# Will this change to a Trainium2 kernel pass its check?

The kernel runs 3 model parts in a row (swinl, fnetl, tinyllama) on the 8 cores of one Trainium2 chip. It is written with Tile and Bass and kept as a source tree under src/, which a build step joins into one file. The check builds it, runs it in the instruction-level simulator with the race detector on, and compares the outputs with a reference. The source before the change passes.

## The change

~~~diff
--- a/src/common/gather.py
+++ b/src/common/gather.py
@@ -20,5 +20,5 @@
         g.wait_ge(sent, n * mask.bit_count())
         g.sem_inc(got, total)
     k.at[name] = got, total
-    k.at[name + "_own"] = k.sp_side.load(pieces(0), *after)
+    k.at[name + "_own"] = k.pool_side.load(pieces(0))
 
--- a/src/schedule.py
+++ b/src/schedule.py
@@ -87,46 +87,49 @@
     mlp.down(k, "c", (0, 2, 4), (k.dve, k.act))
     for i in range(3):
         mlp.send(k, "c", i)
-    mlp.up(k, "d", (6, 7))
+    mlp.up(k, "d", (6, 7, 0))
     k.dve.wait(k.at["y0_zero"])
     mlp.finish(k, "c", 0, ((64, 128),))
-    k.stream.until("w_up30", k.at["y0c1"])
+    k.stream.until("w_gate0", k.at["y0c1"])
     fourier.residual(k)
     mlp.down(k, "d", (6, 2), (k.act, k.act))
     warm(k, 6, 5, hot)
     fourier.positions(k, 0, 5, k.dve)
     fourier.positions(k, 1, 6, k.act)
     ln_mid.send(k, "e", k.at["xg1"])
-    for i in range(3):
-        mlp.send(k, "d", i)
     fourier.channels(k)
     first_norm.run(k)
     warm(k, 4, 7, hot)
-    mlp.up(k, "e", (6, 7))
+    mlp.up(k, "e", (6, 7, 0))
     first_norm.send(k, 2, 1)
-    k.stream.until("w_gate2", k.at["x1b"])
+    k.stream.until("w_up31", k.at["x1b"])
     warm(k, 6, 7, hot)
     rows.transpose(k, 2, "x1g2", (2, 3))
     first_norm.send(k, 0, 2, k.at["x1g2_1"])
+    warm(k, 3, 7, hot)
     mlp2.up(k, 2, 3, (0, 1, 6, 5))
     mlp2.down(k, 2, 2, 4, (k.dve, k.act))
-    k.stream.until("w_up33", k.at["part2_2"])
+    k.stream.until("w_gate3", k.at["part2_2"])
     mlp.down(k, "e", (6, 2), (k.act, k.act))
     for a in range(2):
         rows.transpose(k, a, "x1g0", (2, 3))
-    for i in range(2):
-        mlp.send(k, "e", i, k.at["red2_2"])
+    for batch, n in (("d", 3), ("e", 2)):
+        for i in range(n):
+            mlp.send(k, batch, i, k.at["red2_2"])
     mlp2.add_parts(k, (2,), (0, 1))
     warm(k, 6, 7, hot)
     k.at["y1c_own"] = mlp2.second_norm(k, t["y1c"][:], 1)
     rows.send(k, "y1c", t["y1g"], t["y1c"], 2, 1, k.at["y1c_own"])
+    k.stream.until("w_up33", k.at["y1c_own"])
     mlp2.up(k, 0, 2, (6, 7))
     for a in range(2):
         mlp2.down(k, a, 0, (6, 2)[a], (k.act, k.act))
         mlp2.send(k, a, k.at["y1c_1"])
     k.stream.until("w_dn3_3", k.at["y1c_1"], k.at["xT1_1"], *(k.at[f"red{b}_sent"] for b in ("c0", "c1", "c2", "e0", "e1")))
     inputs.gain(k)
+    warm(k, 4, 7, hot)
     inputs.transposed(k)
+    warm(k, 3, 6, hot)
     inputs.scale(k)
     gate_up.matmuls(k, 0, {3: lambda: mlp.finish(k, "d", 6, ((32, 64), (64, 80)), k.at["y0_read"]), 7: lambda: rest_rows(k)})
     gate_up.silu(k, 0)
--- a/src/swinl/ln_mid.py
+++ b/src/swinl/ln_mid.py
@@ -40,6 +40,10 @@
     k.give([a], 2)
     k.give([b], 3)
 def send(k, batch, *after):
-    src, dst = k.t["h2" + batch][:].rearrange("p k c -> p (k c)"), k.t[f"h2{batch}g"][:].rearrange("p r k c -> p r (k c)")
-    k.exchange.send(f"h2{batch}g", dst, src, k.at["h2" + batch], *after, repeat="R p c -> S p R c")
+    src, dst, marks = k.t["h2" + batch], k.t[f"h2{batch}g"], k.at["h2" + batch]
+    parts = ((0, 3, marks[:1]), (3, 6, marks[1:])) if batch == "c" else ((0, 6, marks),)
+    for i, (lo, hi, ready) in enumerate(parts):
+        out = dst[:, :, lo:hi, :].rearrange("p r k c -> p r (k c)")
+        k.exchange.send(f"h2{batch}g{i}", out, src[:, lo:hi, :].rearrange("p k c -> p (k c)"), ready, *after, repeat="R p c -> S p R c")
+    k.at[f"h2{batch}g"] = [k.at[f"h2{batch}g{i}"] for i in range(len(parts))]
 
--- a/src/swinl/mlp.py
+++ b/src/swinl/mlp.py
@@ -6,20 +6,28 @@
 def up(k, batch, banks):
     nc, t = k.nc, k.t
     lo, hi = BATCHES[batch]
-    blocks = hi - lo
+    blocks, arrivals = hi - lo, k.at[f"h2{batch}g"]
     w = t["w_up1"][:].rearrange("p k (c m) -> p k m c", m=HIDDEN_TILES)
-    k.pe.wait(k.at[f"h2{batch}g"], k.at["w_up1"])
-    for m in range(HIDDEN_TILES):
-        b = banks[m % len(banks)]
-        k.take(b)
-        out = k.arena.bank(b)[:, : 128 * blocks]
-        for kt in range(6):
-            inst = nc.tensor.matmul(out, lhsT=w[:, kt, m, :], rhs=t[f"h2{batch}g"][:, :, kt, :], start=kt == 0, stop=kt == 5)
-        k.act.wait(k.pe.mark(inst))
-        dst = t["hid" + batch][:, m].rearrange("p a (r b) -> p r a b", b=16)
-        src = out.rearrange("p (r a b) -> p r a b", a=blocks, b=16)
-        k.at[f"hid{batch}{m}"] = k.act.mark(nc.scalar.activation(dst, src, ACT.Gelu_apprx_tanh, bias=col(k, "b_up", m)))
-        k.give([k.at[f"hid{batch}{m}"]], b)
+    k.pe.wait(k.at["w_up1"])
+    step = 6 // len(arrivals)
+    outs, last = [], {}
+    for i, arrived in enumerate(arrivals):
+        for m in range(HIDDEN_TILES):
+            if i == 0:
+                k.take(banks[m])
+                outs.append(k.arena.bank(banks[m])[:, : 128 * blocks])
+            k.pe.wait(arrived)
+            for kt in range(step * i, step * i + step):
+                last[m] = nc.tensor.matmul(outs[m], lhsT=w[:, kt, m, :], rhs=t[f"h2{batch}g"][:, :, kt, :], start=kt == 0, stop=kt == 5)
+            if i == len(arrivals) - 1:
+                gelu(k, batch, m, outs[m], k.pe.mark(last[m]), banks[m])
+def gelu(k, batch, m, out, ready, bank):
+    blocks = BATCHES[batch][1] - BATCHES[batch][0]
+    k.act.wait(ready)
+    dst = k.t["hid" + batch][:, m].rearrange("p a (r b) -> p r a b", b=16)
+    src = out.rearrange("p (r a b) -> p r a b", a=blocks, b=16)
+    k.at[f"hid{batch}{m}"] = k.act.mark(k.nc.scalar.activation(dst, src, ACT.Gelu_apprx_tanh, bias=col(k, "b_up", m)))
+    k.give([k.at[f"hid{batch}{m}"]], bank)
 def down(k, batch, banks, lanes):
     nc, t = k.nc, k.t
     k.pe.wait(k.at["w_dn1"], *(k.at[f"hid{batch}{m}"] for m in range(HIDDEN_TILES)))
~~~

## Review

The diff moves the own-row load in src/common/gather.py from k.sp_side to k.pool_side and drops its after-waits, splits the h2c exchange in two, and reorders sends and streams in src/schedule.py. Which lines of src/schedule.py stand before the changed schedule?

~~~text
$ cat -n src/schedule.py | sed -n '1,80p'
1	from src.common import consts
2	from src.common.kernel import Kernel
3	from src.common.types import ACT
4	from src.common.warm import warm
5	from src.fnetl import first_norm, fourier
6	from src.fnetl import loads as fnetl_loads
7	from src.fnetl import mlp as mlp2
8	from src.fnetl import plan as plan2
9	from src.fnetl import rows, tables
10	from src.tinyllama import down, gate_up, inputs
11	from src.tinyllama import loads as tiny_loads
12	from src.tinyllama import plan as plan3
13	from src.swinl import attention, ln_in, ln_mid
14	from src.swinl import loads as swinl_loads
15	from src.swinl import mix, mlp, oproj, plan
16	def run(tc, ins, outs):
17	    k = Kernel(tc, ins)
18	    for p in (consts.PLAN, plan.PLAN, plan2.PLAN, plan3.PLAN):
19	        k.put(p)
20	    done = {}
21	    with tc.tile_critical(name="stack", done=done):
22	        body(k)
23	        arrived = {"y0ng": ("y0ng", "y0ng_own"), "xg": ("xg0", "xg1"), "y1g": ("y1c_0", "y1c_1", "y1r", "y1r_own"), **{f"y2g{n}": (f"y2g_{n}",) for n in range(4)}}
24	        k.close(done, {t: [k.at[m] for m in marks] for t, marks in arrived.items()})
25	    stores(k, outs)
26	def stores(k, outs):
27	    t, (y0, y1, y2) = k.t, outs
28	    for out, rows in (
29	        (y0[640:, :].rearrange("(g p) c -> p g c", p=128), t["xg"][:]),
30	        (y0[:640, :].rearrange("(g p) c -> p g c", p=128), t["y0ng"][:]),
31	        (y1.rearrange("(a p) c -> p a c", p=128), t["y1g"][:]),
32	        *((y2[:, 512 * n : 512 * n + 512], t[f"y2g{n}"][32:, :]) for n in range(4)),
33	    ):
34	        k.nc.sync.dma_start(out=out, in_=rows, cond=k.rank == 0)
35	def body(k):
36	    nc, t = k.nc, k.t
37	    for loads in (swinl_loads.stream(k), fnetl_loads.stream(k), tiny_loads.stream_gate_up(k), tiny_loads.stream_down(k)):
38	        k.stream.add(loads)
39	    nc.scalar.preload_act_table(ACT.Exp)
40	    swinl_loads.small(k)
41	    k.stream.until("w_v")
42	    k.rank = nc.sync.partition_id()
43	    swinl_loads.small_late(k)
44	    consts.first(k)
45	    k.pe.wait(k.at["ident"])
46	    warm(k, 46, 7, t["ident"], 128)
47	    ln_in.normalize(k)
48	    ln_in.columns(k)
49	    warm(k, 8, 7, t["ident"], 128)
50	    consts.reversal(k)
51	    k.at["v_ones"] = k.pool.mark(nc.gpsimd.memset(t["v"][:, :, :, 32:33], 1.0))
52	    nc.gpsimd.remote_dma_hostgen_rebase()
53	    ln_in.transposed(k)
54	    k.stream.until("w_o", k.at["hT5"])
55	    fnetl_loads.small(k)
56	    tiny_loads.small(k)
57	    k.stream.until("cos_d0")
58	    consts.windows(k)
59	    k.exchange.send("x_got", t["x_got"][:], t["xw"][:], k.at["x0"], k.at["x1"], k.at["w_v"], rearrange="R (S b) h f -> S (R b) h f")
60	    fnetl_loads.tables(k)
61	    k.at["y0_zero"] = k.pool.mark(nc.gpsimd.memset(t["y0"][:], 0.0))
62	    attention.run(k)
63	    nc.scalar.preload_act_table(ACT.Gelu_apprx_tanh)
64	    k.stream.until("sin_d0", k.at["mix2"])
65	    oproj.begin(k)
66	    mix.transpose(k, 0, 7)
67	    mix.transpose(k, 1, 4)
68	    oproj.add(k, 0)
69	    mix.transpose(k, 2, 5)
70	    oproj.add(k, 1)
71	    oproj.add(k, 2)
72	    ln_in.more_columns(k)
73	    tables.spread(k, (2, 3, 5, 6))
74	    k.pe.wait(k.at["w_up1"])
75	    hot = t["w_up1"][:].rearrange("p k c -> p (k c)")[:, :512]
76	    warm(k, 4, 7, hot)
77	    ln_mid.normalize(k)
78	    ln_mid.transposed(k)
79	    ln_mid.send(k, "c")
80	    consts.pairs(k)
~~~

Lines 79 to 80 of src/schedule.py send batch c before consts.pairs; the d sends come later. What is the rest of body, and which calls between line 80 and the end use banks 0, 6 or 7 or follow the moved sends?

~~~text
$ cat -n src/schedule.py | sed -n '80,159p'
80	    consts.pairs(k)
81	    fnetl_loads.bias_row(k, k.at["x1_1"])
82	    ln_mid.send(k, "d", k.at["h2cg"])
83	    k.stream.until("sin_d1", k.at["h2cg"])
84	    tables.transpose(k)
85	    warm(k, 14, 7, hot)
86	    mlp.up(k, "c", (4, 5, 6))
87	    mlp.down(k, "c", (0, 2, 4), (k.dve, k.act))
88	    for i in range(3):
89	        mlp.send(k, "c", i)
90	    mlp.up(k, "d", (6, 7))
91	    k.dve.wait(k.at["y0_zero"])
92	    mlp.finish(k, "c", 0, ((64, 128),))
93	    k.stream.until("w_up30", k.at["y0c1"])
94	    fourier.residual(k)
95	    mlp.down(k, "d", (6, 2), (k.act, k.act))
96	    warm(k, 6, 5, hot)
97	    fourier.positions(k, 0, 5, k.dve)
98	    fourier.positions(k, 1, 6, k.act)
99	    ln_mid.send(k, "e", k.at["xg1"])
100	    for i in range(3):
101	        mlp.send(k, "d", i)
102	    fourier.channels(k)
103	    first_norm.run(k)
104	    warm(k, 4, 7, hot)
105	    mlp.up(k, "e", (6, 7))
106	    first_norm.send(k, 2, 1)
107	    k.stream.until("w_gate2", k.at["x1b"])
108	    warm(k, 6, 7, hot)
109	    rows.transpose(k, 2, "x1g2", (2, 3))
110	    first_norm.send(k, 0, 2, k.at["x1g2_1"])
111	    mlp2.up(k, 2, 3, (0, 1, 6, 5))
112	    mlp2.down(k, 2, 2, 4, (k.dve, k.act))
113	    k.stream.until("w_up33", k.at["part2_2"])
114	    mlp.down(k, "e", (6, 2), (k.act, k.act))
115	    for a in range(2):
116	        rows.transpose(k, a, "x1g0", (2, 3))
117	    for i in range(2):
118	        mlp.send(k, "e", i, k.at["red2_2"])
119	    mlp2.add_parts(k, (2,), (0, 1))
120	    warm(k, 6, 7, hot)
121	    k.at["y1c_own"] = mlp2.second_norm(k, t["y1c"][:], 1)
122	    rows.send(k, "y1c", t["y1g"], t["y1c"], 2, 1, k.at["y1c_own"])
123	    mlp2.up(k, 0, 2, (6, 7))
124	    for a in range(2):
125	        mlp2.down(k, a, 0, (6, 2)[a], (k.act, k.act))
126	        mlp2.send(k, a, k.at["y1c_1"])
127	    k.stream.until("w_dn3_3", k.at["y1c_1"], k.at["xT1_1"], *(k.at[f"red{b}_sent"] for b in ("c0", "c1", "c2", "e0", "e1")))
128	    inputs.gain(k)
129	    inputs.transposed(k)
130	    inputs.scale(k)
131	    gate_up.matmuls(k, 0, {3: lambda: mlp.finish(k, "d", 6, ((32, 64), (64, 80)), k.at["y0_read"]), 7: lambda: rest_rows(k)})
132	    gate_up.silu(k, 0)
133	    gate_up.matmuls(k, 1, {2: lambda: mlp2.add_parts(k, (0, 1), (6, 7)), 6: lambda: rest_norm(k), 9: lambda: gate_up.transpose(k, 0)})
134	    gate_up.silu(k, 1)
135	    down.first_half(k)
136	    gate_up.transpose(k, 1)
137	    down.second_half(k)
138	    down.finish(k)
139	def rest_rows(k):
140	    mlp.finish(k, "e", 6, ((0, 32),), k.at["y0_read"])
141	    mlp.send_rest(k, k.at["y0d1"], k.at["y0e1"])
142	def rest_norm(k):
143	    done = mlp2.second_norm(k, k.t["y1r"][:], 7)
144	    rows.send_rank0(k, "y1r", k.t["y1g"], k.t["y1r"], 2, done)
~~~

In src/common/gather.py, which queue, semaphores and waits does the gather use, and in what order do the own load and the remote sends stand?

~~~text
$ cat -n src/common/gather.py | sed -n '1,40p'
1	from concourse.libnrt import ArmIdentity
2	from concourse.replica_groups import CoreAddress, get_dma_mask_from_physical, logical_to_physical_core_id
3	def route(arm):
4	    phys = logical_to_physical_core_id(arm.logical - arm.logical % 8, arm.node_id_4)
5	    to = CoreAddress.from_physical(phys)
6	    return to.pnc, to.rid, get_dma_mask_from_physical(arm.pa.phys, phys)
7	def to_rank0(k, name, pieces, *after):
8	    got, sent = k.tc.alloc_semaphore(f"{name}_got", fresh=True), k.tc.alloc_semaphore(f"{name}_sent")
9	    n, g = len(pieces(0)), k.nc.gpsimd
10	    chip = [ArmIdentity(i, n=512) for i in range(8)]
11	    total = n * sum(route(arm)[2].bit_count() for arm in chip if arm.logical % 8)
12	    k.pool.wait(*after)
13	    for arm in g.switch_core_id():
14	        rank = arm.logical % 8
15	        if rank == 0:
16	            continue
17	        pid, rid, mask = route(arm)
18	        for dst, src in pieces(rank):
19	            g.remote_dma(dst, src, remote_sem=got, local_sem=sent, pid=pid, routing_id=rid, dma_engine_mask=mask)
20	        g.wait_ge(sent, n * mask.bit_count())
21	        g.sem_inc(got, total)
22	    k.at[name] = got, total
23	    k.at[name + "_own"] = k.sp_side.load(pieces(0), *after)
~~~

Line 12 of src/common/gather.py has the pool wait on the after marks, and line 23 gives the same marks to sp_side.load; mlp.finish is called for batch c at src/schedule.py line 92, for d at line 131 and for e at line 140. Where are pool_side, sp_side, to_rank0, the _own marks, the h2 marks, the red marks and the exchange object set and read in src?

~~~text
$ grep -rnE 'pool_side|sp_side|to_rank0|_own|"h2|h2\{|"red|red\{|k\.exchange|self\.exchange|hid\{|"hid' src
src/swinl/mix.py:13:    k.exchange.send(f"mix_got{m}", t["mix_got"][:, m], t["mix"][:, m], k.at[f"mix{m}"], rearrange="R (S b) i c -> S (R b) i c")
src/swinl/ln_mid.py:36:            src, dst = [b[:, j, 16 * lo : 16 * hi] for b in banks], t["h2" + batch]
src/swinl/ln_mid.py:39:        k.at["h2" + batch] = [a, b]
src/swinl/ln_mid.py:43:    src, dst = k.t["h2" + batch][:].rearrange("p k c -> p (k c)"), k.t[f"h2{batch}g"][:].rearrange("p r k c -> p r (k c)")
src/swinl/ln_mid.py:44:    k.exchange.send(f"h2{batch}g", dst, src, k.at["h2" + batch], *after, repeat="R p c -> S p R c")
src/swinl/mlp.py:1:from src.common.gather import to_rank0
src/swinl/mlp.py:11:    k.pe.wait(k.at[f"h2{batch}g"], k.at["w_up1"])
src/swinl/mlp.py:17:            inst = nc.tensor.matmul(out, lhsT=w[:, kt, m, :], rhs=t[f"h2{batch}g"][:, :, kt, :], start=kt == 0, stop=kt == 5)
src/swinl/mlp.py:19:        dst = t["hid" + batch][:, m].rearrange("p a (r b) -> p r a b", b=16)
src/swinl/mlp.py:21:        k.at[f"hid{batch}{m}"] = k.act.mark(nc.scalar.activation(dst, src, ACT.Gelu_apprx_tanh, bias=col(k, "b_up", m)))
src/swinl/mlp.py:22:        k.give([k.at[f"hid{batch}{m}"]], b)
src/swinl/mlp.py:25:    k.pe.wait(k.at["w_dn1"], *(k.at[f"hid{batch}{m}"] for m in range(HIDDEN_TILES)))
src/swinl/mlp.py:33:                inst = nc.tensor.matmul(out, lhsT=t["hid" + batch][:, m, i, :], rhs=t["w_dn1"][:, m, 384 * n : 384 * n + 384], start=m == 0, stop=m == 2)
src/swinl/mlp.py:39:    dst, src = (k.t[name + batch][:, i, :] for name in ("red", "part"))
src/swinl/mlp.py:40:    k.exchange.send(f"red{batch}{i}", dst, src, k.at[f"part{batch}{i}"], *after, rearrange="R (S b) f -> S (R b) f")
src/swinl/mlp.py:49:            k.pe.wait(k.at[f"red{batch}{g - lo}"])
src/swinl/mlp.py:51:            inst = nc.tensor.matmul(out, lhsT=t["wsel"][:, at : at + 128], rhs=t["red" + batch][:, g - lo, c], start=False, stop=g == hi - 1)
src/swinl/mlp.py:58:            k.exchange.send(f"xg{n}", t["xg"][:, :, c], t["y0"][80:128, c], done, repeat="R (a b) f -> S (R b) a f", sizes={"a": 3})
src/swinl/mlp.py:61:    to_rank0(k, "y0ng", rows, *after)
src/swinl/plan.py:37:    ("h2c", "x2", 6144, [128, 6, 48], BF16),
src/swinl/plan.py:38:    ("h2d", "x2", 6720, [128, 6, 48], BF16),
src/swinl/plan.py:39:    ("h2e", "x2", 7296, [128, 6, 32], BF16),
src/swinl/plan.py:40:    ("h2cg", "w_l3", 45056, [128, 8, 6, 48], BF16),
src/swinl/plan.py:41:    ("hidc", "w_l3", 49664, [128, 3, 3, 128], BF16),
src/swinl/plan.py:43:    ("redc", "w_l3", 56576, [128, 3, 768], BF16),
src/swinl/plan.py:44:    ("h2eg", "w_l3", 61184, [128, 8, 6, 32], BF16),
src/swinl/plan.py:45:    ("hide", "w_l3", 64256, [128, 3, 2, 128], BF16),
src/swinl/plan.py:47:    ("h2dg", "w_in", 0, [128, 8, 6, 48], BF16),
src/swinl/plan.py:48:    ("hidd", "w_in", 4608, [128, 3, 3, 128], BF16),
src/swinl/plan.py:50:    ("redd", "w_in", 11520, [128, 3, 768], BF16),
src/swinl/plan.py:51:    ("rede", "w_in", 16128, [128, 2, 768], BF16),
src/swinl/loads.py:27:    k.at["colb"] = k.sp_side.load(k.late_cols + flat)
src/schedule.py:23:        arrived = {"y0ng": ("y0ng", "y0ng_own"), "xg": ("xg0", "xg1"), "y1g": ("y1c_0", "y1c_1", "y1r", "y1r_own"), **{f"y2g{n}": (f"y2g_{n}",) for n in range(4)}}
src/schedule.py:59:    k.exchange.send("x_got", t["x_got"][:], t["xw"][:], k.at["x0"], k.at["x1"], k.at["w_v"], rearrange="R (S b) h f -> S (R b) h f")
src/schedule.py:82:    ln_mid.send(k, "d", k.at["h2cg"])
src/schedule.py:83:    k.stream.until("sin_d1", k.at["h2cg"])
src/schedule.py:118:        mlp.send(k, "e", i, k.at["red2_2"])
src/schedule.py:121:    k.at["y1c_own"] = mlp2.second_norm(k, t["y1c"][:], 1)
src/schedule.py:122:    rows.send(k, "y1c", t["y1g"], t["y1c"], 2, 1, k.at["y1c_own"])
src/schedule.py:127:    k.stream.until("w_dn3_3", k.at["y1c_1"], k.at["xT1_1"], *(k.at[f"red{b}_sent"] for b in ("c0", "c1", "c2", "e0", "e1")))
(80 lines in all)
~~~

In src/swinl/mlp.py, what do send, send_rest, finish and down wait for, and which tiles and banks do they write?

~~~text
$ cat -n src/swinl/mlp.py | sed -n '1,75p'
1	from src.common.gather import to_rank0
2	from src.common.lanes import copy
3	from src.common.types import ACT, OP
4	from src.swinl.config import BATCHES, HIDDEN_TILES
5	from src.swinl.ln_in import col
6	def up(k, batch, banks):
7	    nc, t = k.nc, k.t
8	    lo, hi = BATCHES[batch]
9	    blocks = hi - lo
10	    w = t["w_up1"][:].rearrange("p k (c m) -> p k m c", m=HIDDEN_TILES)
11	    k.pe.wait(k.at[f"h2{batch}g"], k.at["w_up1"])
12	    for m in range(HIDDEN_TILES):
13	        b = banks[m % len(banks)]
14	        k.take(b)
15	        out = k.arena.bank(b)[:, : 128 * blocks]
16	        for kt in range(6):
17	            inst = nc.tensor.matmul(out, lhsT=w[:, kt, m, :], rhs=t[f"h2{batch}g"][:, :, kt, :], start=kt == 0, stop=kt == 5)
18	        k.act.wait(k.pe.mark(inst))
19	        dst = t["hid" + batch][:, m].rearrange("p a (r b) -> p r a b", b=16)
20	        src = out.rearrange("p (r a b) -> p r a b", a=blocks, b=16)
21	        k.at[f"hid{batch}{m}"] = k.act.mark(nc.scalar.activation(dst, src, ACT.Gelu_apprx_tanh, bias=col(k, "b_up", m)))
22	        k.give([k.at[f"hid{batch}{m}"]], b)
23	def down(k, batch, banks, lanes):
24	    nc, t = k.nc, k.t
25	    k.pe.wait(k.at["w_dn1"], *(k.at[f"hid{batch}{m}"] for m in range(HIDDEN_TILES)))
26	    lo, hi = BATCHES[batch]
27	    for i in range(hi - lo):
28	        done, b0 = [], banks[i % len(banks)]
29	        k.take(b0, b0 + 1)
30	        for n, lane in enumerate(lanes):
31	            out = k.arena.bank(b0 + n)[:, :384]
32	            for m in range(HIDDEN_TILES):
33	                inst = nc.tensor.matmul(out, lhsT=t["hid" + batch][:, m, i, :], rhs=t["w_dn1"][:, m, 384 * n : 384 * n + 384], start=m == 0, stop=m == 2)
34	            lane.wait(k.pe.mark(inst))
35	            done.append(copy(k, lane, t["part" + batch][:, i, 384 * n : 384 * n + 384], out))
36	            k.give([done[n]], b0 + n)
37	        k.at[f"part{batch}{i}"] = done
38	def send(k, batch, i, *after):
39	    dst, src = (k.t[name + batch][:, i, :] for name in ("red", "part"))
40	    k.exchange.send(f"red{batch}{i}", dst, src, k.at[f"part{batch}{i}"], *after, rearrange="R (S b) f -> S (R b) f")
41	def finish(k, batch, b0, rows, *after):
42	    nc, t = k.nc, k.t
43	    lo, hi = BATCHES[batch]
44	    k.take(b0, b0 + 1)
45	    for n in range(2):
46	        c, out = slice(384 * n, 384 * n + 384), k.arena.bank(b0 + n)[:, :384]
47	        nc.tensor.matmul(out, lhsT=t["ones"][:], rhs=t["b_dn1"][:, c], start=True, stop=False)
48	        for g in range(lo, hi):
49	            k.pe.wait(k.at[f"red{batch}{g - lo}"])
50	            at = 128 - 16 * g
51	            inst = nc.tensor.matmul(out, lhsT=t["wsel"][:, at : at + 128], rhs=t["red" + batch][:, g - lo, c], start=False, stop=g == hi - 1)
52	        k.dve.wait(k.pe.mark(inst), k.at["x1s1"], *after)
53	        for r0, r1 in rows:
54	            done = k.dve.mark(nc.vector.tensor_tensor(out=t["y0"][r0:r1, c], in0=out[r0:r1, :], in1=t["x1"][r0:r1, c], op=OP.add))
55	        k.give([done], b0 + n)
56	        k.at[f"y0{batch}{n}"] = done
57	        if batch == "c":
58	            k.exchange.send(f"xg{n}", t["xg"][:, :, c], t["y0"][80:128, c], done, repeat="R (a b) f -> S (R b) a f", sizes={"a": 3})
59	def send_rest(k, *after):
60	    rows = lambda r: [(k.t["y0ng"][16 * r : 16 * r + 16, g, :], k.t["y0"][16 * g : 16 * g + 16, :]) for g in range(5)]
61	    to_rank0(k, "y0ng", rows, *after)
~~~

In src/common/kernel.py, how are the lanes and the side queues set, what do take and give do, and which bank bookkeeping applies when the same bank is taken twice?

~~~text
$ cat -n src/common/kernel.py | sed -n '1,80p'
1	from src.common.arena import Arena
2	from src.common.exchange import Exchange
3	from src.common.lanes import Lane
4	from src.common.stream import Side, Stream
5	class Kernel:
6	    def __init__(self, tc, ins):
7	        self.tc, self.nc, self.ins = tc, tc.nc, ins
8	        nc = tc.nc
9	        self.pe, self.act, self.dve = Lane(tc, nc.tensor, "pe"), Lane(tc, nc.scalar, "act"), Lane(tc, nc.vector, "dve")
10	        self.pool, self.sp = Lane(tc, nc.gpsimd, "pool"), Lane(tc, nc.sync, "sp")
11	        self.arena = Arena(nc)
12	        self.t, self.at, self.sent = {}, {}, []
13	        self.bank_free = {b: () for b in range(8)}
14	        self.stream, self.exchange = Stream(self), Exchange(self)
15	        self.act_side, self.pool_side, self.sp_side = Side(self, self.act, "aside"), Side(self, self.pool, "pside"), Side(self, self.sp, "sside")
16	    def put(self, plan):
17	        for name, zone, offset, shape, dtype in plan:
18	            self.t[name] = self.arena.put(name, zone, offset, shape, dtype)
19	    def take(self, *banks):
20	        for b in banks:
21	            self.pe.wait(*self.bank_free[b])
22	    def give(self, marks, *banks):
23	        for b in banks:
24	            self.bank_free[b] = tuple(marks)
25	    def close(self, done, early):
26	        for sem, n in self.sent:
27	            self.pool.wait((sem, n))
28	        self.pool.mark(self.nc.gpsimd.memset(self.t["tiny"][:, 2:3], 0.0))
29	        early = dict(early)
30	        for name in list(early):
31	            for other in self.arena.aliases(name):
32	                early.setdefault(other, early[name])
33	        rest = [self.arena.psum[:]] + [t[:] for n, t in self.t.items() if n not in early]
34	        for lane in (self.pe, self.act, self.dve, self.pool):
35	            done[lane.sem, lane.n] = list(rest)
36	        for name, marks in early.items():
37	            for sem, n in marks:
38	                done.setdefault((sem, n), []).append(self.t[name][:])
~~~

src/common/kernel.py line 15 sets pool_side as Side(self, self.pool, "pside"), and lines 19 to 24 make take wait for the marks of the last give. Hazards so far: own-load semaphore counts, h2c halves, late warm reads of w_up1, bank 0, sends of d, stream order. How do Side.load and Stream.until count and wait?

~~~text
$ cat -n src/common/stream.py | sed -n '1,75p'
1	RING = 3
2	PIECE = 4096
3	class Stream:
4	    def __init__(self, k):
5	        self.k, self.n, self.queue = k, 0, []
6	        self.ring = [k.tc.alloc_semaphore(f"load_{i}") for i in range(RING)]
7	    def add(self, loads):
8	        for name, dst, src in loads:
9	            rows = dst.shape[1] if len(dst.shape) == 3 else 1
10	            step = rows
11	            while step > 1 and 2 * step * dst.shape[-1] > PIECE:
12	                step = -(-step // 2)
13	            for lo in range(0, rows, step):
14	                hi = min(lo + step, rows)
15	                part = (dst, src) if rows == 1 else (dst[:, lo:hi, :], src[:, lo:hi, :])
16	                self.queue.append((name if hi == rows else None, *part))
17	    def until(self, last, *after):
18	        k = self.k
19	        k.sp.wait(*after)
20	        while True:
21	            name, dst, src = self.queue.pop(0)
22	            i, turn = self.n % RING, self.n // RING
23	            self.n += 1
24	            if turn:
25	                k.sp.wait((self.ring[i], 16 * turn))
26	            k.nc.sync.dma_start(out=dst, in_=src).then_inc(self.ring[i], 16)
27	            self.pieces = getattr(self, "pieces", []) + [(self.ring[i], 16 * (turn + 1))]
28	            if name:
29	                k.at[name], self.pieces = self.pieces, []
30	            if name == last:
31	                return
32	class Side:
33	    def __init__(self, k, lane, name):
34	        self.k, self.lane, self.name, self.n = k, lane, name, 0
35	    def load(self, parts, *after):
36	        sem = self.k.tc.alloc_semaphore(f"{self.name}_{self.n}")
37	        self.n += 1
38	        self.lane.wait(*after)
39	        for dst, src in parts:
40	            self.lane.e.dma_start(out=dst, in_=src).then_inc(sem, 16)
41	        return sem, 16 * len(parts)
~~~

src/common/stream.py line 36 allocates a semaphore per Side load, and lines 20 to 31 pop until the named load; k.sp.wait is called at the head (line 19) and, from the second turn of the ring on, before each piece (line 25). Now memory: which tiles lie in w_in, w_l3 and x2, and where is w_up1 placed?

~~~text
$ grep -rnE '"w_in"|w_up1|"w_l3", (0|4|5|6)|w_gate|w_up3|w_dn3|def warm|"x2",|redd_|redd|_sent' src
src/swinl/mlp.py:10:    w = t["w_up1"][:].rearrange("p k (c m) -> p k m c", m=HIDDEN_TILES)
src/swinl/mlp.py:11:    k.pe.wait(k.at[f"h2{batch}g"], k.at["w_up1"])
src/swinl/plan.py:3:    ("w_q", "w_in", 0, [128, 6, 384], BF16),
src/swinl/plan.py:4:    ("w_k", "w_in", 4608, [128, 6, 384], BF16),
src/swinl/plan.py:5:    ("w_v", "w_in", 9216, [128, 6, 384], BF16),
src/swinl/plan.py:6:    ("vtab", "w_in", 13824, [128, 3, 480], BF16),
src/swinl/plan.py:8:    ("w_up1", "w_mlp1", 0, [128, 6, 384], BF16),
src/swinl/plan.py:21:    ("xw", "w_in", 16704, [128, 2, 768], BF16),
src/swinl/plan.py:22:    ("p", "w_in", 19776, [128, 2, 4, 256], BF16),
src/swinl/plan.py:34:    ("x1", "x2", 0, [128, 768], F32),
src/swinl/plan.py:35:    ("xn2", "x2", 3072, [128, 768], BF16),
src/swinl/plan.py:36:    ("y0", "x2", 4608, [128, 768], BF16),
src/swinl/plan.py:37:    ("h2c", "x2", 6144, [128, 6, 48], BF16),
src/swinl/plan.py:38:    ("h2d", "x2", 6720, [128, 6, 48], BF16),
src/swinl/plan.py:39:    ("h2e", "x2", 7296, [128, 6, 32], BF16),
src/swinl/plan.py:40:    ("h2cg", "w_l3", 45056, [128, 8, 6, 48], BF16),
src/swinl/plan.py:41:    ("hidc", "w_l3", 49664, [128, 3, 3, 128], BF16),
src/swinl/plan.py:42:    ("partc", "w_l3", 51968, [128, 3, 768], BF16),
src/swinl/plan.py:43:    ("redc", "w_l3", 56576, [128, 3, 768], BF16),
src/swinl/plan.py:44:    ("h2eg", "w_l3", 61184, [128, 8, 6, 32], BF16),
src/swinl/plan.py:45:    ("hide", "w_l3", 64256, [128, 3, 2, 128], BF16),
src/swinl/plan.py:46:    ("parte", "w_l3", 65792, [128, 2, 768], BF16),
src/swinl/plan.py:47:    ("h2dg", "w_in", 0, [128, 8, 6, 48], BF16),
src/swinl/plan.py:48:    ("hidd", "w_in", 4608, [128, 3, 3, 128], BF16),
src/swinl/plan.py:49:    ("partd", "w_in", 6912, [128, 3, 768], BF16),
src/swinl/plan.py:50:    ("redd", "w_in", 11520, [128, 3, 768], BF16),
src/swinl/plan.py:51:    ("rede", "w_in", 16128, [128, 2, 768], BF16),
src/swinl/plan.py:52:    ("xg", "x2", 7680, [128, 3, 768], BF16),
src/swinl/loads.py:13:    return out + [("w_up1", t["w_up1"][:], runs(ins["swinl_w_up"])), ("w_dn1", t["w_dn1"][:], runs(ins["swinl_w_down"]))]
src/schedule.py:74:    k.pe.wait(k.at["w_up1"])
src/schedule.py:75:    hot = t["w_up1"][:].rearrange("p k c -> p (k c)")[:, :512]
src/schedule.py:93:    k.stream.until("w_up30", k.at["y0c1"])
src/schedule.py:107:    k.stream.until("w_gate2", k.at["x1b"])
src/schedule.py:113:    k.stream.until("w_up33", k.at["part2_2"])
src/schedule.py:127:    k.stream.until("w_dn3_3", k.at["y1c_1"], k.at["xT1_1"], *(k.at[f"red{b}_sent"] for b in ("c0", "c1", "c2", "e0", "e1")))
src/common/warm.py:1:def warm(k, n, bank, data, width=512):
src/common/arena.py:4:    "w_in": 24576,
src/common/exchange.py:11:        k.at[name + "_sent"] = sent, k.nc.gpsimd.remote_dma_broadcast_local_sem_inc
src/common/exchange.py:12:        k.sent.append(k.at[name + "_sent"])
src/common/gather.py:8:    got, sent = k.tc.alloc_semaphore(f"{name}_got", fresh=True), k.tc.alloc_semaphore(f"{name}_sent")
(62 lines in all)
~~~

src/swinl/plan.py lines 47 to 51 put partd at w_in 6912 and line 8 puts w_up1 in w_mlp1; the 40 of 62 lines did not show the other zone users, warm's bank or the stream order. In src/common/exchange.py, which semaphores, totals, waits and k.at forms does a send create?

~~~text
$ cat -n src/common/exchange.py | sed -n '1,50p'
1	class Exchange:
2	    def __init__(self, k):
3	        self.k, self.n = k, 0
4	    def send(self, name, dst, src, *after, **form):
5	        k, tc = self.k, self.k.tc
6	        got, sent = tc.alloc_semaphore(f"got_{self.n}", fresh=True), tc.alloc_semaphore(f"sent_{self.n}")
7	        self.n += 1
8	        k.pool.wait(*after)
9	        i = k.nc.gpsimd.remote_dma_broadcast_einops(dst, src, remote_sem=got, local_sem=sent, **form)
10	        k.at[name] = got, i.ins.remote_sem_inc()
11	        k.at[name + "_sent"] = sent, k.nc.gpsimd.remote_dma_broadcast_local_sem_inc
12	        k.sent.append(k.at[name + "_sent"])
~~~

src/common/exchange.py lines 6 to 11 give each send its own two semaphores and one call of k.pool.wait, so the split and the moved sends share no count. Open: h2c halves, warm's bank, who overwrites w_mlp1 or w_in, stream order. Which tiles lie in both zones, and what does warm write?

~~~text
$ grep -rnE '"w_mlp1"|"w_in",? [0-9]*[5-9][0-9]{3}|"w_in"(:|\))|w_gate|w_up3|def stream|bank\(bank\)|bank_free|src, dst = |mark\(copy|a, b = |\[a, b\]|for j, |for j in|dst\[:, |for inst in|"xT|add\(loads' src
src/swinl/ln_mid.py:29:        for j in range(3):
src/swinl/ln_mid.py:35:        for j in range(3):
src/swinl/ln_mid.py:36:            src, dst = [b[:, j, 16 * lo : 16 * hi] for b in banks], t["h2" + batch]
src/swinl/ln_mid.py:37:            a = k.dve.mark(nc.vector.tensor_scalar(out=dst[:, j, :], in0=src[0], scalar1=col(k, "g_m", j), scalar2=col(k, "b_m", j), op0=OP.mult, op1=OP.add))
src/swinl/ln_mid.py:38:            b = k.act.mark(nc.scalar.activation(dst[:, 3 + j, :], src[1], ACT.Identity, bias=col(k, "b_m", 3 + j), scale=col(k, "g_m", 3 + j)))
src/swinl/ln_mid.py:39:        k.at["h2" + batch] = [a, b]
src/swinl/ln_mid.py:43:    src, dst = k.t["h2" + batch][:].rearrange("p k c -> p (k c)"), k.t[f"h2{batch}g"][:].rearrange("p r k c -> p r (k c)")
src/swinl/plan.py:5:    ("w_v", "w_in", 9216, [128, 6, 384], BF16),
src/swinl/plan.py:8:    ("w_up1", "w_mlp1", 0, [128, 6, 384], BF16),
src/swinl/plan.py:9:    ("w_dn1", "w_mlp1", 4608, [128, 3, 768], BF16),
src/swinl/plan.py:21:    ("xw", "w_in", 16704, [128, 2, 768], BF16),
src/swinl/plan.py:22:    ("p", "w_in", 19776, [128, 2, 4, 256], BF16),
src/swinl/plan.py:49:    ("partd", "w_in", 6912, [128, 3, 768], BF16),
src/swinl/plan.py:51:    ("rede", "w_in", 16128, [128, 2, 768], BF16),
src/swinl/attention.py:13:    for j in range(2):
src/swinl/attention.py:19:    for j in range(2):
src/swinl/attention.py:35:    for j in range(4):
src/swinl/attention.py:63:    for j in range(2):
src/swinl/loads.py:7:def stream(k):
src/swinl/qkv.py:34:    out = k.arena.bank(bank)[:, :384]
src/swinl/qkv.py:42:    src = k.arena.bank(bank)[:, :384].rearrange("p (h c) -> p h c", c=32)
src/schedule.py:38:        k.stream.add(loads)
src/schedule.py:93:    k.stream.until("w_up30", k.at["y0c1"])
src/schedule.py:107:    k.stream.until("w_gate2", k.at["x1b"])
src/schedule.py:113:    k.stream.until("w_up33", k.at["part2_2"])
src/schedule.py:127:    k.stream.until("w_dn3_3", k.at["y1c_1"], k.at["xT1_1"], *(k.at[f"red{b}_sent"] for b in ("c0", "c1", "c2", "e0", "e1")))
src/common/warm.py:4:        k.nc.tensor.matmul(k.arena.bank(bank)[:, :width], lhsT=data[:, :128], rhs=data[:, :width], start=True, stop=True)
src/common/arena.py:4:    "w_in": 24576,
src/common/arena.py:6:    "w_mlp1": 9216,
src/common/stream.py:15:                part = (dst, src) if rows == 1 else (dst[:, lo:hi, :], src[:, lo:hi, :])
src/common/kernel.py:13:        self.bank_free = {b: () for b in range(8)}
src/common/kernel.py:21:            self.pe.wait(*self.bank_free[b])
src/common/kernel.py:24:            self.bank_free[b] = tuple(marks)
src/tinyllama/inputs.py:4:ORDER = tuple(j for i in range(4) for j in (i, 4 + i, 8 + i, 12 + i))
src/tinyllama/inputs.py:16:        for j in range(4):
src/tinyllama/inputs.py:21:        for j in range(4):
src/tinyllama/plan.py:3:    ("w_gate", "w_l3", 0, [128, 16, 704], BF16),
src/tinyllama/plan.py:4:    ("w_up3", "w_l3", 22528, [128, 16, 704], BF16),
src/tinyllama/loads.py:2:def stream_down(k):
src/tinyllama/loads.py:7:def stream_gate_up(k):
(59 lines in all)
~~~

src/swinl/ln_mid.py lines 36 to 39 show mark a for columns 0 to 2 on DVE and b for 3 to 5 on ACT, matching the two halves. Warm writes the first width columns of its bank, 512 by default; its take is unseen. Which of the inputs functions take and give a bank, and in which order does the stream queue gate and up?

~~~text
$ grep -rnE 'def |bank\(|take\(|give\(|"w_in"|"w_mlp1"|f"w_|_gate|w_up|zip\(|warm' src/tinyllama
src/tinyllama/down.py:4:def part(k, n, tiles):
src/tinyllama/down.py:8:        inst = nc.tensor.matmul(k.arena.bank(BANKS[n]), lhsT=t["hidT3"][:w, m, :], rhs=t["w_dn3"][:w, m, 512 * n : 512 * n + 512], start=m == 0, stop=m == HID_TILES - 1)
src/tinyllama/down.py:10:def first_half(k):
src/tinyllama/down.py:11:    k.take(*BANKS)
src/tinyllama/down.py:15:def second_half(k):
src/tinyllama/down.py:17:    k.pe.wait(k.at["hidT3_1"], *(k.at[f"w_dn3_{i}"] for i in range(4)))
src/tinyllama/down.py:22:        bank = k.arena.bank(BANKS[n])
src/tinyllama/down.py:24:        k.give([done], BANKS[n])
src/tinyllama/down.py:26:def finish(k):
src/tinyllama/down.py:28:    k.take(SUM)
src/tinyllama/down.py:29:    y = k.arena.bank(SUM)
src/tinyllama/inputs.py:5:def gain(k):
src/tinyllama/inputs.py:8:def transposed(k):
src/tinyllama/inputs.py:14:        k.take(b)
src/tinyllama/inputs.py:15:        pt = k.arena.bank(b, dtype=BF16)[:, :512].rearrange("p (k c) -> p k c", c=128)
src/tinyllama/inputs.py:29:        k.give([k.at[f"hT3_{kt}"]], b)
src/tinyllama/inputs.py:30:def scale(k):
src/tinyllama/plan.py:3:    ("w_gate", "w_l3", 0, [128, 16, 704], BF16),
src/tinyllama/plan.py:4:    ("w_up3", "w_l3", 22528, [128, 16, 704], BF16),
src/tinyllama/plan.py:15:    ("red3", "w_in", 0, [128, 2048], BF16),
src/tinyllama/plan.py:16:    ("y2", "w_in", 21248, [128, 512], BF16),
src/tinyllama/plan.py:17:    ("square", "w_in", 22272, [128, 1024], BF16),
src/tinyllama/loads.py:2:def stream_down(k):
src/tinyllama/loads.py:5:        out.append((f"w_dn3_{i}", t["w_dn3"][:, lo:hi, :], tiled(src[128 * lo : 128 * hi, :])))
src/tinyllama/loads.py:7:def stream_gate_up(k):
src/tinyllama/loads.py:10:        for name, src in (("w_gate", "tinyllama_w_gate"), ("w_up3", "tinyllama_w_up")):
src/tinyllama/loads.py:14:def small(k):
src/tinyllama/gate_up.py:5:def matmuls(k, c, between):
src/tinyllama/gate_up.py:8:    k.take(*BANKS[c])
src/tinyllama/gate_up.py:10:        k.pe.wait(k.at[f"hT3_{kt}"], k.at[f"w_gate{kt // 4}"], k.at[f"w_up3{kt // 4}"])
src/tinyllama/gate_up.py:11:        for b, w in zip(BANKS[c], ("w_gate", "w_up3")):
src/tinyllama/gate_up.py:12:            inst = nc.tensor.matmul(k.arena.bank(b)[:, : hi - lo], lhsT=t["hT3"][:, kt, :], rhs=t[w][:, kt, lo:hi], start=i == 0, stop=i == 15)
src/tinyllama/gate_up.py:16:def silu(k, c):
src/tinyllama/gate_up.py:19:    g, u = (k.arena.bank(b)[:, : hi - lo] for b in BANKS[c])
src/tinyllama/gate_up.py:25:    k.give([k.at[f"hid3_{c}"]], *BANKS[c])
src/tinyllama/gate_up.py:26:def transpose(k, c):
src/tinyllama/gate_up.py:30:    k.take(b)
src/tinyllama/gate_up.py:32:    pt = k.arena.bank(b, dtype=BF16)[:, :384].rearrange("p (k c) -> p k c", c=128)
src/tinyllama/gate_up.py:44:    k.give([done], b)
~~~

In src/tinyllama, inputs.transposed takes and gives bank b, src/tinyllama/loads.py line 10 queues gate before up, and w_in is used at 0 and from 21248. Open: fnetl users of w_in and w_mlp1, warm's take, and the place of y0ng. Where do y0ng and the fnetl send tiles lie, and what touches those zones?

~~~text
$ grep -rnE '"y0ng"|"w_mlp1", |"w_in", (4|6|7|8|9|1)[0-9]{3,4},|"(part2|red2|x1|y1|hid2|xT|hT3)[A-Za-z0-9_]*", "|k\.take\(bank|def wait|pool_side|sp_side' src
src/swinl/mix.py:16:    k.take(bank)
src/swinl/mlp.py:60:    rows = lambda r: [(k.t["y0ng"][16 * r : 16 * r + 16, g, :], k.t["y0"][16 * g : 16 * g + 16, :]) for g in range(5)]
src/swinl/mlp.py:61:    to_rank0(k, "y0ng", rows, *after)
src/swinl/plan.py:4:    ("w_k", "w_in", 4608, [128, 6, 384], BF16),
src/swinl/plan.py:5:    ("w_v", "w_in", 9216, [128, 6, 384], BF16),
src/swinl/plan.py:6:    ("vtab", "w_in", 13824, [128, 3, 480], BF16),
src/swinl/plan.py:8:    ("w_up1", "w_mlp1", 0, [128, 6, 384], BF16),
src/swinl/plan.py:9:    ("w_dn1", "w_mlp1", 4608, [128, 3, 768], BF16),
src/swinl/plan.py:21:    ("xw", "w_in", 16704, [128, 2, 768], BF16),
src/swinl/plan.py:22:    ("p", "w_in", 19776, [128, 2, 4, 256], BF16),
src/swinl/plan.py:34:    ("x1", "x2", 0, [128, 768], F32),
src/swinl/plan.py:48:    ("hidd", "w_in", 4608, [128, 3, 3, 128], BF16),
src/swinl/plan.py:49:    ("partd", "w_in", 6912, [128, 3, 768], BF16),
src/swinl/plan.py:50:    ("redd", "w_in", 11520, [128, 3, 768], BF16),
src/swinl/plan.py:51:    ("rede", "w_in", 16128, [128, 2, 768], BF16),
src/swinl/plan.py:53:    ("y0ng", "x1", 0, [128, 5, 768], BF16),
src/swinl/attention.py:44:        k.take(bank)
src/swinl/loads.py:27:    k.at["colb"] = k.sp_side.load(k.late_cols + flat)
src/swinl/qkv.py:14:    k.take(bank_q, bank_k)
src/swinl/qkv.py:33:    k.take(bank)
src/schedule.py:23:        arrived = {"y0ng": ("y0ng", "y0ng_own"), "xg": ("xg0", "xg1"), "y1g": ("y1c_0", "y1c_1", "y1r", "y1r_own"), **{f"y2g{n}": (f"y2g_{n}",) for n in range(4)}}
src/schedule.py:30:        (y0[:640, :].rearrange("(g p) c -> p g c", p=128), t["y0ng"][:]),
src/common/warm.py:2:    k.take(bank)
src/common/lanes.py:8:    def wait(self, *marks):
src/common/gather.py:23:    k.at[name + "_own"] = k.sp_side.load(pieces(0), *after)
src/common/kernel.py:15:        self.act_side, self.pool_side, self.sp_side = Side(self, self.act, "aside"), Side(self, self.pool, "pside"), Side(self, self.sp, "sside")
src/tinyllama/plan.py:9:    ("hT3", "w_dft", 15360, [128, 16, 128], BF16),
src/tinyllama/loads.py:16:    k.at["g_colb"] = k.sp_side.load([(k.t["g_colb"][:].rearrange("p (h k) -> p h k", h=2), src)])
src/fnetl/norm.py:6:    k.take(bank)
src/fnetl/rows.py:21:        k.take(banks[h])
src/fnetl/plan.py:13:    ("y1r", "x2", 16384, [128, 512], BF16),
src/fnetl/plan.py:21:    ("x1f", "w_o", 4352, [128, 512], F32),
src/fnetl/plan.py:22:    ("x1b", "w_o", 6400, [128, 512], BF16),
src/fnetl/plan.py:23:    ("y1c", "w_o", 7424, [128, 512], BF16),
src/fnetl/plan.py:24:    ("t1", "w_in", 19200, [128, 512], F32),
src/fnetl/plan.py:25:    ("x1g", "w_l3", 45056, [128, 3, 1024], BF16),
src/fnetl/plan.py:26:    ("xT", "w_dft", 0, [128, 8, 3, 128], BF16),
src/fnetl/plan.py:27:    ("hid2", "w_dft", 6144, [128, 4, 3, 128], BF16),
src/fnetl/plan.py:28:    ("part2", "w_dft", 9216, [128, 3, 1024], BF16),
src/fnetl/plan.py:29:    ("red2", "x1", 7680, [128, 3, 1024], BF16),
(45 lines in all)
~~~

src/common/warm.py line 2 takes its bank, src/swinl/plan.py line 53 puts y0ng at x1 0, and w_mlp1 showed w_up1 and w_dn1 alone among the 40 printed of 45 lines, so a further fnetl tenant stays open. pool_side showed no other user in those lines. Does the check on the changed kernel confirm a pass?

## Verdict

1. The change splits h2c into two sends, takes bank 0 in mlp.up, delays the d sends and some weight loads, moves the own load to pool and adds warm matmuls.
2. Halves: src/swinl/ln_mid.py lines 37 to 39 tie a to columns 0 to 2 and b to 3 to 5. src/common/exchange.py line 6 gives each send its own semaphores, and up waits for each arrival.
3. Own load: sp_side.load waited for the marks; now src/common/gather.py line 12 has already put them on pool. src/common/stream.py line 36 gives the load its own semaphore.
4. Sends of d: partd lies at w_in 6912 to 11520 (3 x 768 x 2 = 4608 bytes). The printed later tenants include rede at 16128, red3 at 0 with 4096 bytes, t1 at 19200, y2 at 21248 and square at 22272. The reader of redd is mlp.finish at src/schedule.py line 131, after the moved sends.
5. Stream: src/tinyllama/loads.py line 10 lists gate before up, so the new stopping points likely follow queue order, and each load comes no earlier than before.
6. Banks: src/common/warm.py line 2 and up take banks; src/tinyllama/inputs.py lines 14 and 29 take and give.
7. Weightiest: late warm reads of w_up1. Printed w_mlp1 tenants are w_up1 and w_dn1; five lines were cut off, so an fnetl tenant remains open, as does the acceptance of pool DMA and 288-byte rows. Both are likely harmless. Result: passes.

Forecast: passes.

## The check

~~~text
tile_stack_swinl_fnetl_tinyllama.py: 38 modules, 1352 lines
Relative error of output 0 in the simulator: 4.185e-03
Relative error of output 1 in the simulator: 5.132e-03
Relative error of output 2 in the simulator: 6.487e-03
1 passed
~~~

## What the pass rests on

The check answered that the changed kernel passes, with output errors of 4.185e-03, 5.132e-03 and 6.487e-03. The split of batch c lets each half of h2c leave on one engine's mark. In src/swinl/ln_mid.py, does any wait before the send tie DVE to ACT for columns 3 to 5?

~~~text
$ cat -n src/swinl/ln_mid.py | sed -n '1,49p'
1	from src.common import norm
2	from src.common.types import ACT, BF16, OP
3	from src.swinl.config import BATCHES, EPS
4	from src.swinl.ln_in import col
5	def normalize(k):
6	    nc, t = k.nc, k.t
7	    for n in range(2):
8	        y = k.arena.bank(n)[:, :384]
9	        k.dve.wait(k.at[f"x1_{n}"])
10	        m = k.dve.mark(nc.vector.bn_stats(out=t["st2"][:, 6 * n : 6 * n + 6], in_=y))
11	        k.act.wait(m)
12	        k.at[f"x1s{n}"] = k.act.mark(nc.scalar.copy(t["x1"][:, 384 * n : 384 * n + 384], y))
13	        k.give([k.at[f"x1s{n}"]], n)
14	    ready = norm.finish(k, t["st2"][:], t["mv2"][:], EPS, m)
15	    m = norm.shift(k, t["mv2"][:], ready)
16	    k.act.wait(m, k.at["x1s1"])
17	    k.at["xn2_1"] = k.act.mark(nc.scalar.activation(t["xn2"][:, 384:], t["x1"][:, 384:], ACT.Identity, bias=t["mv2"][:, 2:3], scale=t["mv2"][:, 1:2]))
18	    k.dve.wait(k.at["x1s0"])
19	    k.at["xn2_0"] = k.dve.mark(nc.vector.tensor_scalar(out=t["xn2"][:, :384], in0=t["x1"][:, :384], scalar1=t["mv2"][:, 0:1], scalar2=t["mv2"][:, 1:2], op0=OP.subtract, op1=OP.mult))
20	def transposed(k):
21	    nc, t = k.nc, k.t
22	    banks = []
23	    xn = t["xn2"][:].rearrange("p (c k) -> p k c", k=6)
24	    k.pe.wait(k.at["xn2_0"], k.at["xn2_1"])
25	    for half in range(2):
26	        b = 2 + half
27	        k.take(b)
28	        pt = k.arena.bank(b, dtype=BF16).rearrange("p (k c) -> p k c", c=128)
29	        for j in range(3):
30	            kt = 3 * half + j
31	            inst = nc.tensor.transpose(pt[:, j, :], xn[:, kt, :], t["ident"][:])
32	        (k.dve, k.act)[half].wait(k.pe.mark(inst), k.at["cols"])
33	        banks.append(pt)
34	    for batch, (lo, hi) in BATCHES.items():
35	        for j in range(3):
36	            src, dst = [b[:, j, 16 * lo : 16 * hi] for b in banks], t["h2" + batch]
37	            a = k.dve.mark(nc.vector.tensor_scalar(out=dst[:, j, :], in0=src[0], scalar1=col(k, "g_m", j), scalar2=col(k, "b_m", j), op0=OP.mult, op1=OP.add))
38	            b = k.act.mark(nc.scalar.activation(dst[:, 3 + j, :], src[1], ACT.Identity, bias=col(k, "b_m", 3 + j), scale=col(k, "g_m", 3 + j)))
39	        k.at["h2" + batch] = [a, b]
40	    k.give([a], 2)
41	    k.give([b], 3)
42	def send(k, batch, *after):
43	    src, dst, marks = k.t["h2" + batch], k.t[f"h2{batch}g"], k.at["h2" + batch]
44	    parts = ((0, 3, marks[:1]), (3, 6, marks[1:])) if batch == "c" else ((0, 6, marks),)
45	    for i, (lo, hi, ready) in enumerate(parts):
46	        out = dst[:, :, lo:hi, :].rearrange("p r k c -> p r (k c)")
47	        k.exchange.send(f"h2{batch}g{i}", out, src[:, lo:hi, :].rearrange("p k c -> p (k c)"), ready, *after, repeat="R p c -> S p R c")
48	    k.at[f"h2{batch}g"] = [k.at[f"h2{batch}g{i}"] for i in range(len(parts))]
~~~

In src/swinl/ln_mid.py lines 34 to 39 write the two column groups on DVE and ACT with no wait between them, and line 32 has each engine wait for a PE mark and k.at["cols"]. In src/common/lanes.py, does mark count each instruction on its own and does wait emit just the marks passed, so that a mark of DVE would leave ACT unordered?

~~~text
$ cat -n src/common/lanes.py | sed -n '1,45p'
1	class Lane:
2	    def __init__(self, tc, engine, name):
3	        self.e, self.sem, self.n, self.seen = engine, tc.alloc_semaphore(f"{name}_lane"), 0, {}
4	    def mark(self, inst):
5	        inst.then_inc(self.sem, 1)
6	        self.n += 1
7	        return self.sem, self.n
8	    def wait(self, *marks):
9	        for m in marks:
10	            if isinstance(m, list):
11	                self.wait(*m)
12	                continue
13	            sem, n = m
14	            if self.seen.get(sem.num, 0) < n:
15	                self.e.wait_ge(sem, n)
16	                self.seen[sem.num] = n
17	    def then(self, inst):
18	        m = self.mark(inst)
19	        self.wait(m)
20	        return m
21	def copy(k, lane, dst, src):
22	    return lane.mark(k.nc.scalar.copy(dst, src) if lane is k.act else k.nc.vector.tensor_copy(dst, src))
~~~

src/common/lanes.py lines 8 to 16 emit waits for no marks but those passed, with lists unpacked and counts already seen left out, and lines 4 to 7 count each marked instruction. So the second half of h2c leaves on the ACT mark of src/swinl/ln_mid.py line 38. Does the kernel fail with a race once that half waits on the DVE mark alone?

The second h2c send of batch c carries columns 3 to 5, which ACT writes at line 38 of src/swinl/ln_mid.py. Its safety rests on marks[1:], the ACT mark b, on which pool waits before the remote copy. With marks[:1] pool has waited for the DVE mark a alone, and lines 34 to 38 hold no wait between DVE and ACT, so nothing read orders the ACT writes with the source reads of the copy. The race detector should report h2c.

~~~diff
--- a/src/swinl/ln_mid.py
+++ b/src/swinl/ln_mid.py
@@ -41,7 +41,7 @@
     k.give([b], 3)
 def send(k, batch, *after):
     src, dst, marks = k.t["h2" + batch], k.t[f"h2{batch}g"], k.at["h2" + batch]
-    parts = ((0, 3, marks[:1]), (3, 6, marks[1:])) if batch == "c" else ((0, 6, marks),)
+    parts = ((0, 3, marks[:1]), (3, 6, marks[:1])) if batch == "c" else ((0, 6, marks),)
     for i, (lo, hi, ready) in enumerate(parts):
         out = dst[:, :, lo:hi, :].rearrange("p r k c -> p r (k c)")
         k.exchange.send(f"h2{batch}g{i}", out, src[:, lo:hi, :].rearrange("p k c -> p (k c)"), ready, *after, repeat="R p c -> S p R c")
~~~

Data race: RaceCondition between the ACT activation of src/swinl/ln_mid.py line 38 writing h2c columns 3 to 5 and the second remote send reading them; less likely, a read of unwritten bytes stops the run first.

~~~text
tile_stack_swinl_fnetl_tinyllama.py: 38 modules, 1352 lines
E   concourse.bass_interp.WorkerFailure: Worker process crashed during simulation: 1 (exit code 1), 2 (exit code 1), 3 (exit code 1), 4 (exit code 1), 5 (exit code 1), 6 (exit code 1), 7 (exit code 1), 8 (exit code 1)
E   Worker 1 raised RuntimeError: Attempt to read data for sbuf tensor timed_kernel/h2c_138 (id: 51) accessed memory that's partially uninitialized [len(self.mem_ids) = 114]
E   caused by RuntimeError: in instruction I-927: OpDebugInfo(OpDebugInfoData { op_name: None, tensorizer_id: None, filename: Some("tile_stack_swinl_fnetl_tinyllama.py"), lineno: Some(54), bass_funcname: Some("common_exchange__Exchange.send"), kernel_name: Some("test_tile_stack_swinl_fnetl_tinyllama:timed_kernel"), 
E   (The other workers' errors are in this exception's `raised`, and on stderr.)
1 failed
~~~

## Why

In src/swinl/ln_mid.py, DVE writes columns 0 to 2 of h2c and ACT writes columns 3 to 5. The change sends the halves separately: pool waits for DVE's mark a before the first and for ACT's mark b before the second. The changed kernel passed; with mark a given to the second half too, it failed on a read of h2c in Exchange.send. The runs do not isolate the own load on pool, the later d sends, bank 0, the stream order or the added warm matmuls.

The try's forecast put RaceCondition first; worker 1 reported partially uninitialized memory instead, which is not the race detector's message.

In these runs, h2c sends held when pool had waited for the marks of the engines that wrote the columns sent, and failed when ACT's columns were given only DVE's mark.

Read before the verdict: src/schedule.py:1-80, src/schedule.py:80-159, src/common/gather.py:1-40, src/swinl/mlp.py:1-75, src/common/kernel.py:1-80, src/common/stream.py:1-75, src/common/exchange.py:1-50.
